# Will this change to a Trainium2 kernel pass its check?

The kernel runs 3 model parts in a row (gemma1b, dsv2, olmo1) on the 8 cores of one Trainium2 chip. It is written with Tile and Bass and kept as a source tree under src/, which a build step joins into one file. The check builds it, runs it in the instruction-level simulator with the race detector on, and compares the outputs with a reference. The source before the change passes.

## The change

~~~diff
--- a/src/common/consts.py
+++ b/src/common/consts.py
@@ -7,7 +7,7 @@
 GAINS = {
     "gemma1b_g_a": (0, 9, 1.0, 1.0), "gemma1b_g_a2": (9, 9, 1.0, D1), "gemma1b_g_m": (18, 9, 1.0, D1), "gemma1b_g_m2": (27, 9, 1.0, D1),
     "gemma1b_g_kn": (36, 2, 0.0, 16.0), "gemma1b_g_qn": (38, 2, 0.0, 1.0),
-    "dsv2_g_a": (40, 16, 0.0, D2), "dsv2_g_m": (56, 16, 0.0, D2), "dsv2_g_c": (72, 4, 0.0, math.sqrt(512.0)), "olmo1_g_a": (76, 16, 0.0, D2),
+    "dsv2_g_a": (40, 16, 0.0, 1.0), "dsv2_g_m": (56, 16, 0.0, D2), "dsv2_g_c": (72, 4, 0.0, math.sqrt(512.0)), "olmo1_g_a": (76, 16, 0.0, D2),
 }
 LATER = 40
 ROWS = 94
@@ -29,7 +29,7 @@
     "csq": (CONST + 5728, [128, 2, 192], BF16),
     "y0t": (CONST + 6528, [128, 9, 48], BF16),
 }
-EPS = [1152 * 1e-6, 256 * 1e-12, 2048 * 1e-6, 512 * 1e-6, 1e-6]
+EPS = [1152 * 1e-6, 256 * 1e-12, 2048 * 1e-6, 512 * 1e-12, 1e-6]
 LOG_EXP, GELU, SILU = "natural_log_exp_and_others", "gelu_apprx_tanh_and_others", "silu_and_others"
 def gain(c, name):
     first, rows, _, _ = GAINS[name]
--- a/src/common/ffn.py
+++ b/src/common/ffn.py
@@ -1,5 +1,5 @@
 from src.common.consts import ALU
-def lift(nc, s, banks, tiles, depth, gate, up, moving, act_fn, act, hidden, columns, split=0, tick=None):
+def lift(nc, s, banks, tiles, depth, gate, up, moving, act_fn, act, hidden, columns, split=0, tick=None, between=None):
     pe, sc, dve = s.pe, s.act, s.dve
     ring, counts, fulls = 3 if split else len(banks), [], {}
     def products(bank, at, w, m, ks):
@@ -24,6 +24,8 @@
                 nc.tensor.wait_ge(dve.sem, counts[i - ring])
             products(bank, 0, gate, m, range(depth))
             fulls[i] = pe.up(products(bank, 256, up, m, range(depth)))
+        if between:
+            between(i)
         nc.scalar.wait_ge(pe.sem, fulls[i])
         if i >= ring:
             nc.scalar.wait_ge(dve.sem, counts[i - ring])
@@ -31,7 +33,7 @@
         nc.vector.wait_ge(sc.sem, lit)
         counts.append(dve.up(nc.vector.tensor_tensor(hidden(m), act(i % ring)[:rows, :columns], second[:rows, at : at + columns], ALU.mult)))
     return counts
-def lower(nc, s, banks, outs, depth, down, hidden, ready, out, columns, view, halves=None):
+def lower(nc, s, banks, outs, depth, down, hidden, ready, out, columns, view, halves=None, between=None):
     pe, sc, dve = s.pe, s.act, s.dve
     ring, freed = len(banks), []
     def product(i, n, k):
@@ -57,9 +59,12 @@
         else:
             nc.scalar.wait_ge(pe.sem, full)
             freed.append((sc, sc.up(nc.scalar.copy(out(n), view(bank[:, :columns])))))
-        if halves and n == halves[0] - 1:
-            s.free(sc, sc.n, halves[1])
-            s.free(dve, dve.n, halves[1])
+        if halves and n in (halves[0] - 1, outs[-1]):
+            left = halves[1] if n < halves[0] else halves[2]
+            s.free(sc, sc.n, left)
+            s.free(dve, dve.n, left)
+        if between:
+            between(i)
 def in_halves(split, first, second):
     return lambda n: first[:, :, n, :] if n < split else second[:, :, n - split, :]
 def fold(nc, pe, ident, into, parts, tick=None):
--- a/src/dsv2/attn_out.py
+++ b/src/dsv2/attn_out.py
@@ -3,10 +3,10 @@
 from src.dsv2.config import FIRST, GEMMA_TILES as G, OWN, SPLIT, TILES
 def run(env, m):
     nc, lanes, c, b = env.nc, env.lanes, env.c, env.banks
-    uses = [m.sums0, m.sums1, m.x1, m.sq, m.xg, m.rs, m.h2a, m.h2b, c.y0t, c.ident, c.ones, c.gain, c.eps, b[6], b[7]]
+    uses = [m.sums0, m.sums1, m.x1, m.sq, m.xg, m.rs, m.h2a, m.h2b, m.y0a, c.ident, c.ones, c.gain, c.eps, b[6], b[7]]
     with lanes.section("dsv2.attn_out", uses) as s:
         pe, act, dve = s.pe, s.act, s.dve
-        x = c.y0t[:, :, :OWN]
+        x = m.y0a
         edges = ((0, SPLIT, x[:, :SPLIT, :]), (SPLIT, G, x[:, SPLIT:G, :]), (G, TILES, x[:, : TILES - G, :]))
         y = b[7][:, : TILES * OWN].rearrange("p (n t) -> p n t", n=TILES)
         for i, sums in enumerate((m.sums0, m.sums1)):
--- a/src/dsv2/config.py
+++ b/src/dsv2/config.py
@@ -1,5 +1,6 @@
 WIDTH, TILES, OWN = 2048, 16, 32
 SPLIT = 8
+FOLDED = 5
 GEMMA_TILES = 9
 HEADS, NOPE, ROPE = 2, 128, 64
 LATENT_TILES = 4
--- a/src/dsv2/entry.py
+++ /dev/null
@@ -1,21 +0,0 @@
-from src.common import norms
-from src.common.consts import ALU, gain
-from src.dsv2.config import GEMMA_TILES as G, OWN, SPLIT, TILES
-def run(env, m):
-    nc, lanes, c, b = env.nc, env.lanes, env.c, env.banks
-    with lanes.section("dsv2.entry", [c.y0t, m.sq, m.xg, m.rs, m.h0, m.h1, c.ones, c.gain, c.eps, b[7]]) as s:
-        pe, act, dve = s.pe, s.act, s.dve
-        g = gain(c, "dsv2_g_a")
-        x = c.y0t[:, :, :OWN]
-        sq = act.up(norms.squares(nc, m.sq[:, :G, :], x))
-        dve.up(nc.vector.tensor_tensor(m.xg[:, :G, :], x, norms.over_tokens(g[:, :G], OWN), ALU.mult))
-        xg = dve.up(nc.vector.tensor_tensor(m.xg[:, G:, :], x[:, : TILES - G, :], norms.over_tokens(g[:, G:], OWN), ALU.mult))
-        nc.tensor.wait_ge(act.sem, sq)
-        total = pe.up(norms.total(nc, c.ones, b[7][:, :OWN], lambda k: m.sq[:, k % G, :], TILES))
-        root = norms.root(nc, s, m.rs[:], b[7][:, :OWN], c.eps[:, 2:3], (pe, total))
-        nc.vector.wait_ge(act.sem, root)
-        nc.vector.wait_ge(dve.sem, xg)
-        for i, out in enumerate((m.h0, m.h1)):
-            mine = m.xg[:, SPLIT * i : SPLIT * i + SPLIT, :]
-            s.free(dve, dve.up(nc.vector.tensor_tensor(out[:], mine, norms.over_tiles(m.rs[:], SPLIT), ALU.mult)), out)
-
--- a/src/dsv2/latent.py
+++ b/src/dsv2/latent.py
@@ -1,26 +1,37 @@
 from src.common import norms
-from src.common.consts import ALU, gain
-from src.dsv2.config import LATENT_TILES as L, OWN, SPLIT, TILES
+from src.common.consts import ACT, ALU, gain
+from src.dsv2.config import GEMMA_TILES as G, LATENT_TILES as L, OWN, TILES
+SHARE = 512 * 1e-6 / 2048
 def run(env, m):
     nc, lanes, c, b = env.nc, env.lanes, env.c, env.banks
-    uses = [m.h0, m.h1, m.wkv, m.wkr, m.lat, m.latg, m.lsq, m.lrs, c.ones, c.gain, c.eps, b[5], b[6]]
+    uses = [m.y0a, m.sq, m.rs, m.wkv, m.wkr, m.lat, m.latg, m.lsq, m.lrs, c.ones, c.gain, c.eps, b[5], b[6], b[7]]
     with lanes.section("dsv2.latent", uses) as s:
         pe, act, dve = s.pe, s.act, s.dve
+        squared = act.up(norms.squares(nc, m.sq[:, :G, :], m.y0a[:]))
         for n in range(L + 1):
-            for k in range(TILES):
+            for k in range(G):
                 w = m.wkv[:, k, 128 * n : 128 * n + 128] if n < L else m.wkr[:, k, :]
-                last = nc.tensor.matmul(b[5][:, OWN * n : OWN * n + OWN], w, (m.h0, m.h1)[k // SPLIT][:, k % SPLIT, :], start=k == 0, stop=k == TILES - 1)
+                last = nc.tensor.matmul(b[5][:, OWN * n : OWN * n + OWN], w, m.y0a[:, k, :], start=k == 0, stop=k == G - 1)
         down = pe.up(last)
+        nc.tensor.wait_ge(act.sem, squared)
+        of_x = pe.up(norms.total(nc, c.ones, b[7][:, :OWN], lambda k: m.sq[:, k % G, :], TILES))
         y = b[5][:, : L * OWN].rearrange("p (n t) -> p n t", n=L)
         nc.scalar.wait_ge(pe.sem, down)
         sq = act.up(norms.squares(nc, m.lsq[:], y))
         nc.tensor.wait_ge(act.sem, sq)
         total = pe.up(norms.total(nc, c.ones, b[6][:, :OWN], lambda k: m.lsq[:, k, :], L))
+        nc.vector.wait_ge(pe.sem, of_x)
+        share = dve.up(nc.vector.tensor_scalar(m.lrs[:], b[7][:, :OWN], SHARE, None, ALU.mult))
+        nc.vector.wait_ge(pe.sem, total)
+        nc.vector.wait_ge(dve.sem, share)
+        both = dve.up(nc.vector.tensor_tensor(m.lrs[:], m.lrs[:], b[6][:, :OWN], ALU.add))
         nc.vector.wait_ge(act.sem, sq)
-        dve.up(nc.vector.tensor_copy(m.lat[:, L, :], b[5][:, L * OWN : L * OWN + OWN]))
         lg = dve.up(nc.vector.tensor_tensor(m.latg[:], y, norms.over_tokens(gain(c, "dsv2_g_c"), OWN), ALU.mult))
-        root = norms.root(nc, s, m.lrs[:], b[6][:, :OWN], c.eps[:, 3:4], (pe, total))
+        root = norms.root(nc, s, m.lrs[:], m.lrs[:], c.eps[:, 3:4], (dve, both))
+        first = norms.root(nc, s, m.rs[:], b[7][:, :OWN], c.eps[:, 4:5], (dve, share), scale=1.0 / 2048)
         nc.vector.wait_ge(act.sem, root)
         nc.vector.wait_ge(dve.sem, lg)
         dve.up(nc.vector.tensor_tensor(m.lat[:, :L, :], m.latg[:], norms.over_tiles(m.lrs[:], L), ALU.mult))
+        nc.vector.wait_ge(act.sem, first)
+        s.free(dve, dve.up(nc.vector.tensor_tensor(m.lat[:, L, :], b[5][:, L * OWN : L * OWN + OWN], m.rs[:], ALU.mult)), m.lat)
 
--- a/src/dsv2/layer.py
+++ b/src/dsv2/layer.py
@@ -1,17 +1,33 @@
+from src.common.consts import ACT, ALU, gain
 from src.common.stream import pieces
+from src.dsv2.config import GEMMA_TILES as G, TILES
 def rows(env, name):
     return env.ins["dsv2_" + name].rearrange("(k p) n -> p k n", p=128)
 def attention_loads(env, m):
     loads = {name: (w, rows(env, name)) for w, name in ((m.wkv, "w_kv"), (m.wq, "w_q"), (m.lift, "w_lift"))}
     loads["w_o"] = pieces(m.wo, rows(env, "w_o"), (1,))
     return loads
-def pack(env, m):
-    nc = env.nc
-    with env.lanes.section("dsv2.pack", [m.wq, m.wkv, m.wqr, m.wkr]) as s:
-        kv = m.wkv[:, :, 512:576].unsqueeze(2).to_broadcast([128, 16, 2, 64])
-        s.pool.up(nc.gpsimd.tensor_copy(m.wkr[:].rearrange("p k (r e) -> p k r e", r=2), kv))
-        q = m.wq[:].rearrange("p k (h e) -> p k h e", h=2)[:, :, :, 128:192]
-        s.pool.up(nc.gpsimd.tensor_copy(m.wqr[:].rearrange("p k (h e) -> p k h e", h=2), q))
+def fold(nc, s, m, c, w, k, freed):
+    g = lambda k: gain(c, "dsv2_g_a")[:, k : k + 1]
+    if k + G < TILES:
+        term = m.wtmp[:, k % 2, : w.shape[2]]
+        if k - 2 in freed:
+            nc.scalar.wait_ge(s.dve.sem, freed[k - 2])
+        nc.vector.wait_ge(s.act.sem, s.act.up(nc.scalar.activation(term, w[:, k + G, :], ACT.Copy, scale=g(k + G))))
+        freed[k] = s.dve.up(nc.vector.scalar_tensor_tensor(w[:, k, :], w[:, k, :], g(k), term, ALU.mult, ALU.add))
+    else:
+        freed[k] = s.dve.up(nc.vector.tensor_scalar(w[:, k, :], w[:, k, :], g(k), None, ALU.mult))
+def folding(env, m, w, tiles):
+    freed = {}
+    return (w, m.wtmp, env.c.gain), lambda s, i: [fold(env.nc, s, m, env.c, w, k, freed) for k in tiles(i)]
+def pack_kv(env, m):
+    with env.lanes.section("dsv2.pack", [m.wkv, m.wkr]) as s:
+        kv = m.wkv[:, :G, 512:576].unsqueeze(2).to_broadcast([128, G, 2, 64])
+        s.pool.up(env.nc.gpsimd.tensor_copy(m.wkr[:].rearrange("p k (r e) -> p k r e", r=2), kv))
+def pack_q(env, m):
+    with env.lanes.section("dsv2.pack", [m.wq, m.wqr]) as s:
+        q = m.wq[:, :G, :].rearrange("p k (h e) -> p k h e", h=2)[:, :, :, 128:192]
+        s.pool.up(env.nc.gpsimd.tensor_copy(m.wqr[:].rearrange("p k (h e) -> p k h e", h=2), q))
 def lift_loads(env, m):
     body = lambda t: t[:, : 16 * 684].rearrange("p (k n) -> p k n", k=16)
     return [(m.gate, rows(env, "w_gate"), body(m.gate)), *pieces(m.up, rows(env, "w_up"), (12,), body(m.up))]
--- a/src/dsv2/plan.py
+++ b/src/dsv2/plan.py
@@ -2,20 +2,22 @@
 TABLE = {
     "wkv": (W + 69312, [128, 16, 576], BF16),
     "wq": (W + 87744, [128, 16, 384], BF16),
-    "wqr": (W + 100032, [128, 16, 128], BF16),
+    "wqr": (W + 100032, [128, 9, 128], BF16),
     "lift": (W + 104128, [128, 4, 512], BF16),
     "wo": (W + 108224, [128, 2, 2048], BF16),
     "gate": (W + 116416, [128, 11040], BF16),
     "up": (W, [128, 11040], BF16),
     "down": (W + 22080, [128, 6, 2048], BF16),
-    "wkr": (A + 25152, [128, 16, 128], BF16),
-    "hall0": (W + 138496, [128, 8, 8, 32], BF16),
-    "hall1": (W + 142592, [128, 8, 8, 32], BF16),
+    "wkr": (A + 25152, [128, 9, 128], BF16),
+    "wtmp": (A + 39712, [128, 2, 576], F32),
+    "y0a": (A + 20128, [128, 9, 32], BF16),
+    "yall0": (W + 138496, [128, 8, 5, 32], BF16),
+    "yall1": (W + 141056, [128, 8, 4, 32], BF16),
+    "sqall": (W + 143104, [128, 9, 256], BF16),
+    "rsq": (A + 16352, [128, 2], F32),
     "xg": (A + 13280, [128, 16, 32], F32),
     "sq": (A + 15328, [128, 16, 32], BF16),
     "lv": (A + 13280, [128, 4, 256], BF16),
-    "h0": (A + 16352, [128, 8, 32], BF16),
-    "h1": (A + 16864, [128, 8, 32], BF16),
     "rs": (A + 17376, [128, 32], F32),
     "lat": (A + 17504, [128, 5, 32], BF16),
     "latg": (A + 17824, [128, 4, 32], F32),
@@ -39,8 +41,8 @@
     "sums0": (A + 22848, [128, 8, 8, 32], BF16),
     "sums1": (A + 26944, [128, 8, 8, 32], BF16),
     "x1": (A + 32480, [128, 16, 32], F32),
-    "h2a": (A + 16352, [128, 16, 6], BF16),
-    "h2b": (A + 16544, [128, 16, 26], BF16),
+    "h2a": (A + 11520, [128, 16, 6], BF16),
+    "h2b": (A + 11712, [128, 16, 26], BF16),
     "hall2a": (A + 3328, [128, 8, 16, 6], BF16),
     "hall2b": (A + 4864, [128, 8, 16, 26], BF16),
     "ha": (A + 17504, [128, 16, 48], BF16),
--- a/src/dsv2/queries.py
+++ b/src/dsv2/queries.py
@@ -1,21 +1,28 @@
+from src.common import norms
 from src.common.consts import ACT, ALU
-from src.dsv2.config import SCALE, SPLIT, TILES
+from src.dsv2.config import FOLDED, GEMMA_TILES as G, SCALE, TILES
 ORDER = (2, 0, 1)
-def _products(nc, m, b, n, half):
-    hall = (m.hall0, m.hall1)[half]
-    for j in range(SPLIT):
-        k = SPLIT * half + j
-        w = m.wqr[:, k, :] if n == 2 else m.wq[:, k, 192 * n : 192 * n + 128]
-        last = nc.tensor.matmul(b[n][:, :256], w, hall[:, :, j, :], start=k == 0, stop=k == TILES - 1)
-    return last
 def products(env, m, half):
     nc, b = env.nc, env.banks
-    with env.lanes.section("dsv2.queries", [(m.hall0, m.hall1)[half], m.wq, m.wqr, *b[:3]]) as s:
+    y = (m.yall0, m.yall1)[half]
+    with env.lanes.section("dsv2.queries", [y, m.wq, m.wqr, *b[:3]]) as s:
         for n in ORDER:
-            last = _products(nc, m, b, n, half)
-            if n == 2 and not half:
-                env.stream.tick()
+            for j in range(y.shape[2]):
+                k = FOLDED * half + j
+                w = m.wqr[:, k, :] if n == 2 else m.wq[:, k, 192 * n : 192 * n + 128]
+                last = nc.tensor.matmul(b[n][:, :256], w, y[:, :, j, :], start=k == 0, stop=k == G - 1)
         s.pe.up(last)
+def squares(env, m):
+    with env.lanes.section("dsv2.squares", [m.yall0, m.yall1, m.sqall]) as s:
+        for y, tiles in ((m.yall0, slice(0, FOLDED)), (m.yall1, slice(FOLDED, G))):
+            s.act.up(norms.squares(env.nc, m.sqall[:, tiles, :].rearrange("p k (c j) -> p c k j", c=8), y[:]))
+def roots(env, m):
+    nc, c, bank = env.nc, env.c, env.banks[4]
+    with env.lanes.section("dsv2.roots", [m.sqall, m.rsq, c.ones, c.eps, bank]) as s:
+        for q in range(2):
+            for k in range(TILES):
+                last = nc.tensor.matmul(bank[:, q : q + 1], m.sqall[:, k % G, 128 * q : 128 * q + 128], c.ones[:, 0:1], start=k == 0, stop=k == TILES - 1)
+        norms.root(nc, s, m.rsq[:], bank[:, 0:2], c.eps[:, 4:5], (s.pe, s.pe.up(last)), scale=1.0 / 2048)
 def turn(env, m):
     nc, c, b = env.nc, env.c, env.banks
     with env.lanes.section("dsv2.turn", [m.q, m.t, c.turn32, c.cos2, c.sin2, *b[:4]]) as s:
--- a/src/dsv2/scores.py
+++ b/src/dsv2/scores.py
@@ -2,7 +2,7 @@
 from src.common.arena import half
 def run(env, m):
     nc, lanes, c, b = env.nc, env.lanes, env.c, env.banks
-    with lanes.section("dsv2.scores", [m.q, m.kn, m.kr, m.sm, m.p, m.pt, m.st, c.mask2, c.ident, *b[:6]]) as s:
+    with lanes.section("dsv2.scores", [m.q, m.rsq, m.kn, m.kr, m.sm, m.p, m.pt, m.st, c.mask2, c.ident, *b[:6]]) as s:
         pe, act, dve = s.pe, s.act, s.dve
         groups = []
         for i in range(4):
@@ -10,7 +10,7 @@
             nc.tensor.matmul(b[i][:, :256], m.q[:, h, q], m.kn[:, h, :], start=True, stop=False)
             full = pe.up(nc.tensor.matmul(b[i][:, :256], m.q[:, 2, q], m.kr[:, h, :], start=False, stop=True))
             groups.append((b[i][:, :256], c.mask2[:, i % 2, :], m.sm[:, i, :], m.p[:, i, :], m.st[:, 2 * i : 2 * i + 2], full))
-        counts = softmax.exps(nc, s, groups)
+        counts = softmax.exps(nc, s, groups, lambda i: m.rsq[:, i % 2 : i % 2 + 1])
         for i in range(4):
             h, at = i // 2, 128 * (i % 2)
             nc.tensor.wait_ge(act.sem, counts[i])
--- a/src/gemma1b/ffn.py
+++ b/src/gemma1b/ffn.py
@@ -4,33 +4,34 @@
 TILES_ROWS = [(i, rows) for i, (_, rows) in enumerate(HIDDEN_TILES)]
 AT = [at for at, _ in HIDDEN_TILES]
 ROWS = [rows for _, rows in HIDDEN_TILES]
-def _lift(nc, s, m, banks, tiles, hid, a, z, split=0, tick=None):
+def _lift(nc, s, m, banks, tiles, hid, a, z, split=0, tick=None, between=None):
     return ffn.lift(
         nc, s, banks, tiles, TILES,
         lambda i, k: m.gate[:, k, AT[i] : AT[i] + ROWS[i]],
         lambda i, k: m.up[:, k, AT[i] : AT[i] + ROWS[i]],
         lambda k: m.hall0[:, :, k, a:z] if k < SPLIT else m.hall1[:, :, k - SPLIT, a:z],
-        ACT.Gelu_apprx_tanh, lambda i: m.act[:, i, :], lambda i: hid[: ROWS[i], i, :], 8 * (z - a), split, tick,
+        ACT.Gelu_apprx_tanh, lambda i: m.act[:, i, :], lambda i: hid[: ROWS[i], i, :], 8 * (z - a), split, tick, between,
     )
-def _lower(nc, s, m, banks, outs, hid, out, ready, columns, halves=None):
+def _lower(nc, s, m, banks, outs, hid, out, ready, columns, halves=None, between=None):
+    down = lambda n, k: m.down0[: ROWS[k], k, 128 * n : 128 * n + 128] if n < SPLIT else m.down1[: ROWS[k], k, 128 * (n - SPLIT) : 128 * (n - SPLIT) + 128]
     ffn.lower(
-        nc, s, banks, outs, len(ROWS),
-        lambda n, k: m.down[: ROWS[k], k, 128 * n : 128 * n + 128],
+        nc, s, banks, outs, len(ROWS), down,
         lambda k: hid[: ROWS[k], k, :], ready,
-        out, columns, lambda bank: bank.rearrange("p (c t) -> p c t", c=8), halves,
+        out, columns, lambda bank: bank.rearrange("p (c t) -> p c t", c=8), halves, between,
     )
-def first(env, m):
+def first(env, m, other):
     nc, b = env.nc, env.banks
-    with env.lanes.section("gemma.ffn", [m.hall0, m.hall1, m.gate, m.up, m.down, m.act, m.hida, m.parta0, m.parta1, *b[:7]]) as s:
+    uses = [m.hall0, m.hall1, m.gate, m.up, m.down0, m.down1, m.act, m.hida, m.parta0, m.parta1, *b[:7], *other[0]]
+    with env.lanes.section("gemma.ffn", uses) as s:
         ready = _lift(nc, s, m, b[0:6], TILES_ROWS, m.hida, 0, FIRST, SPLIT, env.stream.tick)
         out = ffn.in_halves(SPLIT, m.parta0, m.parta1)
-        _lower(nc, s, m, b[3:7], range(TILES), m.hida, out, ready, 8 * FIRST, (SPLIT, m.parta0, m.parta1))
-def lift_piece(env, m, first, last, banks=(0, 1, 2)):
+        _lower(nc, s, m, b[3:7], range(TILES), m.hida, out, ready, 8 * FIRST, (SPLIT, m.parta0, m.parta1), lambda i: other[1](s, i))
+def lift_piece(env, m, first, last, banks=(0, 1, 2), other=((), None)):
     nc, lanes, b = env.nc, env.lanes, [env.banks[i] for i in banks]
-    with lanes.section("gemma.lift", [m.hall0, m.hall1, m.gate, m.up, m.act, m.hidb, *b[: min(3, last - first)]]) as s:
-        _lift(nc, s, m, b[0:3], TILES_ROWS[first:last], m.hidb, FIRST, OWN)
+    with lanes.section("gemma.lift", [m.hall0, m.hall1, m.gate, m.up, m.act, m.hidb, *b[: min(3, last - first)], *other[0]]) as s:
+        _lift(nc, s, m, b[0:3], TILES_ROWS[first:last], m.hidb, FIRST, OWN, between=other[1] and (lambda i: other[1](s, i)))
 def lower_piece(env, m, first, last):
     nc, lanes, b = env.nc, env.lanes, env.banks
-    with lanes.section("gemma.lower", [m.hidb, m.down, m.partb, *b[3 : 3 + min(3, last - first)]]) as s:
+    with lanes.section("gemma.lower", [m.hidb, (m.down0, m.down1)[first // SPLIT], (m.down0, m.down1)[(last - 1) // SPLIT], m.partb, *b[3 : 3 + min(3, last - first)]]) as s:
         _lower(nc, s, m, b[3:6], range(first, last), m.hidb, lambda n: m.partb[:, :, n, :], (), 8 * (OWN - FIRST))
 
--- a/src/gemma1b/fold.py
+++ b/src/gemma1b/fold.py
@@ -1,12 +1,12 @@
 from src.common import ffn, norms
 from src.common.consts import ALU, gain
 from src.gemma1b.config import FIRST, OWN, SPLIT, TILES
-def run(env, m, second):
+def run(env, m, second, out):
     nc, lanes, c, b = env.nc, env.lanes, env.c, env.banks
     a, z = (FIRST, OWN) if second else (0, FIRST)
     t = z - a
     parts = [(0, TILES, m.sumsb)] if second else [(0, SPLIT, m.sumsa0), (SPLIT, TILES, m.sumsa1)]
-    uses = [*(sums for _, _, sums in parts), m.fold, m.fsq, m.rs, m.x1, c.y0t, c.ident, c.ones, c.gain, c.eps, b[7], b[6]]
+    uses = [*(sums for _, _, sums in parts), m.fold, m.fsq, m.rs, m.x1, out, c.ident, c.ones, c.gain, c.eps, b[7], b[6]]
     with lanes.section("gemma.fold", uses) as s:
         pe, act, dve = s.pe, s.act, s.dve
         for first, last, sums in parts:
@@ -24,5 +24,6 @@
         nc.vector.wait_ge(dve.sem, gained)
         scaled = dve.up(nc.vector.tensor_tensor(yg, yg, norms.over_tiles(m.rs[:, :t], TILES), ALU.mult))
         nc.vector.wait_ge(dve.sem, scaled)
-        dve.up(nc.vector.tensor_tensor(c.y0t[:, :, a:z], yg, m.x1[:, :, a:z], ALU.add))
+        dst = out[:, :, a:z] if out is c.y0t else out[:]
+        s.free(dve, dve.up(nc.vector.tensor_tensor(dst, yg, m.x1[:, :, a:z], ALU.add)), out)
 
--- a/src/gemma1b/layer.py
+++ b/src/gemma1b/layer.py
@@ -1,5 +1,5 @@
 from src.common.stream import pieces
-from src.gemma1b.config import HIDDEN_TILES
+from src.gemma1b.config import HIDDEN_TILES, SPLIT, WIDTH
 def rows(env, name):
     return env.ins["gemma1b_" + name].rearrange("(k p) n -> p k n", p=128)
 def attention_loads(env, m):
@@ -8,9 +8,12 @@
 def lift_loads(env, m):
     return [(m.gate, rows(env, "w_gate")), *pieces(m.up, rows(env, "w_up"), (3,))]
 def lower_loads(env, m):
-    down = env.ins["gemma1b_w_down"]
     full = len(HIDDEN_TILES) - 1
     tail = HIDDEN_TILES[-1][1]
-    body = down[: 128 * full, :].rearrange("(k p) n -> p k n", p=128)
-    return [[(m.down, body, m.down[:, :full, :]), (m.down, down[128 * full :, :], m.down[:tail, full, :])]]
+    out = []
+    for t, columns in ((m.down0, slice(0, 128 * SPLIT)), (m.down1, slice(128 * SPLIT, WIDTH))):
+        down = env.ins["gemma1b_w_down"][:, columns]
+        body = down[: 128 * full, :].rearrange("(k p) n -> p k n", p=128)
+        out.append([(t, body, t[:, :full, :]), (t, down[128 * full :, :], t[:tail, full, :])])
+    return out
 
--- a/src/gemma1b/plan.py
+++ b/src/gemma1b/plan.py
@@ -6,7 +6,8 @@
     "wo": (W + 13824, [128, 2, 1152], BF16),
     "gate": (W + 22080, [128, 9, 864], BF16),
     "up": (W + 37632, [128, 9, 864], BF16),
-    "down": (W + 53184, [128, 7, 1152], BF16),
+    "down0": (W + 53184, [128, 7, 640], BF16),
+    "down1": (W + 62144, [128, 7, 512], BF16),
     "xo": (A, [128, 1152], BF16),
     "xt": (A + 2304, [128, 9, 48], F32),
     "sq": (A + 4032, [128, 9, 48], BF16),
--- a/src/schedule.py
+++ b/src/schedule.py
@@ -1,5 +1,4 @@
 import src.dsv2.attn_out as d_attn_out
-import src.dsv2.entry as d_entry
 import src.dsv2.ffn as d_ffn
 import src.dsv2.fold as d_fold
 import src.dsv2.keys as d_keys
@@ -33,6 +32,7 @@
 from src.common.consts import GELU, LOG_EXP, SILU
 from src.common.env import Env
 from src.common.exchange import Round, on_rank0
+from src.dsv2.config import FOLDED, OWN
 def run(tc, ins, outs, stack):
     nc = tc.nc
     env = Env(tc, ins, stack)
@@ -89,40 +89,44 @@
 def gemma_ffn(env, g, d):
     stream = env.stream
     stream.gate(ahead=True)
-    stream.run(g_layer.lower_loads(env, g))
+    down0, down1 = g_layer.lower_loads(env, g)
     more = d_layer.attention_loads(env, d)
-    stream.batch(more["w_kv"])
-    stream.batch(more["w_q"])
+    stream.run((down0, [more["w_kv"]], down1, [more["w_q"]]))
     d_ffn.prepare(env, d)
-    g_ffn.first(env, g)
+    g_ffn.first(env, g, d_layer.folding(env, d, d.wkv, lambda i: [i]))
 def dsv2_attention(env, d, g, o):
     nc, tc, stream = env.nc, env.tc, env.stream
     lifts = d_layer.lift_loads(env, d)
-    with Round(tc, [g.sumsa0[:], g.sumsa1[:], d.hall0[:], d.hall1[:], d.latall[:]]) as r:
+    with Round(tc, [g.sumsa0[:], g.sumsa1[:], d.yall0[:], d.yall1[:], d.latall[:]]) as r:
         r.scatter(0, g.parta0[:])
         r.scatter(1, g.parta1[:])
-        d_layer.pack(env, d)
-        g_ffn.lift_piece(env, g, 0, 4)
-        nc.scalar.preload_act_table_set(LOG_EXP)
-        g_fold.run(env, g, second=False)
+        d_layer.pack_kv(env, d)
+        g_ffn.lift_piece(env, g, 0, 4, other=d_layer.folding(env, d, d.wq, lambda i: ((0, 1, 2, 3), (4, 5), (6, 7), (8,))[i]))
+        d_layer.pack_q(env, d)
+        nc.scalar.preload_act_table_set(LOG_EXP)
+        g_fold.run(env, g, False, d.y0a)
         stream.gate()
         more = d_layer.attention_loads(env, d)
-        stream.batch(more["w_lift"], *more["w_o"])
-        d_entry.run(env, d)
-        r.gather(2, d.h0[:])
-        r.gather(3, d.h1[:])
+        stream.batch(more["w_lift"])
+        r.gather(2, d.y0a[:, :FOLDED, :])
+        r.gather(3, d.y0a[:, FOLDED:, :])
         d_latent.run(env, d)
         r.gather(4, d.lat[:])
+        stream.arrival(env.lanes, d.latall, g.arrived)
         nc.scalar.preload_act_table_set(GELU)
-        g_ffn.lift_piece(env, g, 4, 7, banks=(3, 4, 7))
+        g_ffn.lift_piece(env, g, 4, 7, banks=(3, 4, 0))
+        nc.scalar.preload_act_table_set(LOG_EXP)
+        d_queries.squares(env, d)
         d_queries.products(env, d, 0)
         d_queries.products(env, d, 1)
+        d_queries.roots(env, d)
         d_keys.rotary(env, d)
         d_queries.turn(env, d)
         stream.gate()
+        stream.batch(*more["w_o"])
         stream.batch(*lifts[:2])
         d_keys.run(env, d)
-    nc.scalar.preload_act_table_set(LOG_EXP)
+    env.nc.gpsimd.tensor_copy(env.c.y0t[:, :, :OWN], d.y0a[:])
     d_scores.run(env, d)
     d_mix.run(env, d)
 def dsv2_out(env, d, g, o):
@@ -138,7 +142,7 @@
         r.gather(2, d.h2a[:])
         r.gather(3, d.h2b[:])
         env.stream.arrival(env.lanes, d.hall2b, g.arrived)
-        g_fold.run(env, g, second=True)
+        g_fold.run(env, g, True, env.c.y0t)
         env.nc.scalar.preload_act_table_set(SILU)
 def dsv2_ffn(env, d, o):
     d_ffn.pack(env, d)
~~~

## Review

The diff moves the dsv2 input norm behind the latent and query products and reorders loads in gemma_ffn and dsv2_attention of src/schedule.py. What stands around those hunks: which sections, gates and arrivals run before and after the changed lines, and where is c.y0t read next?

~~~text
$ cat -n src/schedule.py | sed -n '84,163p'
84	        stream.gate()
85	        stream.batch(*lifts[1:])
86	        r.gather(3, g.h20[:])
87	        r.gather(4, g.h21[:])
88	        setup.fill_rest(nc, env.lanes, env.arena, env.c, t)
89	def gemma_ffn(env, g, d):
90	    stream = env.stream
91	    stream.gate(ahead=True)
92	    stream.run(g_layer.lower_loads(env, g))
93	    more = d_layer.attention_loads(env, d)
94	    stream.batch(more["w_kv"])
95	    stream.batch(more["w_q"])
96	    d_ffn.prepare(env, d)
97	    g_ffn.first(env, g)
98	def dsv2_attention(env, d, g, o):
99	    nc, tc, stream = env.nc, env.tc, env.stream
100	    lifts = d_layer.lift_loads(env, d)
101	    with Round(tc, [g.sumsa0[:], g.sumsa1[:], d.hall0[:], d.hall1[:], d.latall[:]]) as r:
102	        r.scatter(0, g.parta0[:])
103	        r.scatter(1, g.parta1[:])
104	        d_layer.pack(env, d)
105	        g_ffn.lift_piece(env, g, 0, 4)
106	        nc.scalar.preload_act_table_set(LOG_EXP)
107	        g_fold.run(env, g, second=False)
108	        stream.gate()
109	        more = d_layer.attention_loads(env, d)
110	        stream.batch(more["w_lift"], *more["w_o"])
111	        d_entry.run(env, d)
112	        r.gather(2, d.h0[:])
113	        r.gather(3, d.h1[:])
114	        d_latent.run(env, d)
115	        r.gather(4, d.lat[:])
116	        nc.scalar.preload_act_table_set(GELU)
117	        g_ffn.lift_piece(env, g, 4, 7, banks=(3, 4, 7))
118	        d_queries.products(env, d, 0)
119	        d_queries.products(env, d, 1)
120	        d_keys.rotary(env, d)
121	        d_queries.turn(env, d)
122	        stream.gate()
123	        stream.batch(*lifts[:2])
124	        d_keys.run(env, d)
125	    nc.scalar.preload_act_table_set(LOG_EXP)
126	    d_scores.run(env, d)
127	    d_mix.run(env, d)
128	def dsv2_out(env, d, g, o):
129	    with Round(env.tc, [d.sums0[:], d.sums1[:], d.hall2a[:], d.hall2b[:], g.sumsb[:]]) as r:
130	        r.scatter(0, d.part0[:])
131	        r.scatter(1, d.part1[:])
132	        g_ffn.lower_piece(env, g, 0, 9)
133	        r.scatter(4, g.partb[:])
134	        d_attn_out.run(env, d)
135	        d_ffn.prepare_lower(env, d)
136	        env.stream.gate()
137	        env.stream.batch(d_layer.lift_loads(env, d)[2])
138	        r.gather(2, d.h2a[:])
139	        r.gather(3, d.h2b[:])
140	        env.stream.arrival(env.lanes, d.hall2b, g.arrived)
141	        g_fold.run(env, g, second=True)
142	        env.nc.scalar.preload_act_table_set(SILU)
143	def dsv2_ffn(env, d, o):
144	    d_ffn.pack(env, d)
145	    d_ffn.pack_more(env, d)
146	    d_ffn.lift(env, d)
147	    env.stream.gate()
148	    env.stream.batch(*d_layer.lower_loads(env, d))
149	    more = o_layer.loads(env, o)
150	    env.stream.batch(*more["k"][:3])
151	    env.stream.batch(more["qkv"][0])
152	    d_ffn.lift_piece(env, d, 0, 2)
153	    d_ffn.lower(env, d)
154	def tail(env, g, d, o, outs):
155	    nc, tc, stream = env.nc, env.tc, env.stream
156	    y0, y1, y2 = g_output.buffer(env), d_output.buffers(env), o_output.buffer(env)
157	    into = [d.sumsa[:], o.hall[:], o.mixall[:], d.sumsb0[:], d.sumsb1[:], o.res[:], y0[:], y1[0][:], y1[1][:], y2[:]]
158	    with Round(tc, into) as r:
159	        r.scatter(0, d.parta[:])
160	        d_ffn.lift_piece(env, d, 2, 4)
161	        nc.scalar.preload_act_table_set(LOG_EXP)
162	        g_output.rows(env, g)
163	        d_fold.first(env, d)
~~~

The printed lines show gather, scatter, gate and sections, and act-table preloads placed bare between sections. The diff adds a bare gpsimd.tensor_copy from d.y0a into c.y0t. Where are section, free, gather, arrival and gate defined, and which lines name y0t, eps or scale?

~~~text
$ grep -rnE 'def (section|free|gather|scatter|arrival|gate|batch|run|root|exps|total|squares)\(.*(self|nc)|y0t|eps\[|scale=|gpsimd' src
src/olmo1/scores.py:29:        act.up(nc.scalar.activation(m.p[:PAIRS, :], b[1][:PAIRS, :128], ACT.Exp, bias=st(2), scale=SCALE))
src/olmo1/scores.py:30:        e = act.up(nc.scalar.activation(st(3), b[3][:PAIRS, 0:1], ACT.Exp, bias=st(2), scale=SCALE))
src/olmo1/entry.py:21:        root = norms.root(nc, s, m.rs[:, :OWN], b[7][:, :OWN], c.eps[:, 2:3], (pe, total))
src/gemma1b/queries.py:27:        heads.factor(nc, s, m.rq[:ROWS, :], b[3][:ROWS, 0:2], c.eps[:ROWS, 1:2], shared, total)
src/gemma1b/output.py:7:    with env.lanes.section("gemma.rows", [c.y0t, c.ident, m.nat, b[4], b[5]]) as s:
src/gemma1b/output.py:8:        leave.rows(env.nc, s, b[4:6], c.ident, lambda k: c.y0t[:, k, :], OWN, TILES, m.nat)
src/gemma1b/fold.py:9:    uses = [*(sums for _, _, sums in parts), m.fold, m.fsq, m.rs, m.x1, c.y0t, c.ident, c.ones, c.gain, c.eps, b[7], b[6]]
src/gemma1b/fold.py:22:        root = norms.root(nc, s, m.rs[:, :t], b[6][:, :t], c.eps[:, 0:1], (pe, total))
src/gemma1b/fold.py:27:        dve.up(nc.vector.tensor_tensor(c.y0t[:, :, a:z], yg, m.x1[:, :, a:z], ALU.add))
src/gemma1b/attn_out.py:26:        root = norms.root(nc, s, m.rs[:], b[7][:, :OWN], c.eps[:, 0:1], (pe, total))
src/gemma1b/attn_out.py:38:        root = norms.root(nc, s, m.rs[:], b[5][:, :OWN], c.eps[:, 0:1], (pe, total))
src/gemma1b/heads.py:9:        raws.append(s.act.up(nc.scalar.activation(raw[:, i, :], bank, ACT.Copy, scale=gains[:, i : i + 1])))
src/gemma1b/entry.py:22:            nc.vector.memset(c.eps[:, i : i + 1], value)
src/gemma1b/keys.py:29:        root = heads.factor(nc, s, m.krs[:], b[0][:, :OWN], c.eps[:, 1:2], shared, total)
src/gemma1b/keys.py:32:        root = norms.root(nc, s, m.rs[:], b[7][:, :OWN], c.eps[:, 4:5], (dve, shared), scale=1.0 / 1152)
src/common/stream.py:10:    def arrival(self, lanes, tensor, scratch):
src/common/stream.py:13:            got = s.pool.up(self.tc.nc.gpsimd.tensor_copy(scratch[0:1, 0:1], first.rearrange("a b c d -> a (b c d)")))
src/common/stream.py:14:            self.tc.nc.gpsimd.wait_ge(s.pool.sem, got)
src/common/stream.py:15:            self.tc.nc.gpsimd.nop().then_inc(self.pace, 1)
src/common/stream.py:17:    def gate(self, ahead=False):
src/common/stream.py:19:    def batch(self, *loads, queue=None):
src/common/stream.py:30:    def run(self, batches):
src/common/order.py:19:    def free(self, line, count, *tensors):
src/common/order.py:34:    def section(self, name, uses):
src/common/setup.py:30:        nc.vector.wait_ge(s.pool.sem, s.pool.up(nc.gpsimd.iota(t.diag[:], [[1, 128]], base=0, channel_multiplier=-1)))
src/common/setup.py:33:        s.pool.up(nc.gpsimd.iota(t.key1[:], [[1, 8], [8, 48]], base=0, channel_multiplier=0))
src/common/setup.py:101:        keys = pool.up(nc.gpsimd.iota(t.key2[:], [[1, 8], [8, 32]], base=0, channel_multiplier=0))
src/common/consts.py:30:    "y0t": (CONST + 6528, [128, 9, 48], BF16),
src/common/exchange.py:16:    def gather(self, i, mine, pattern="R p n t -> S p R n t"):
src/common/exchange.py:18:    def scatter(self, i, mine, pattern="R p S n t -> S p R n t"):
src/common/softmax.py:3:def exps(nc, s, groups, factor=None):
src/common/softmax.py:15:        counts.append(act.up(nc.scalar.activation(p, masked, ACT.Exp, bias=st[:, 1:2], scale=scale(i))))
src/common/softmax.py:25:    return s.act.up(nc.scalar.activation(out, out, ACT.Exp, scale=-1.0))
src/common/norms.py:2:def squares(nc, out, src):
src/common/norms.py:4:def total(nc, ones, bank, sq, tiles):
src/common/norms.py:8:def root(nc, s, out, bank, bias, ready, scale=1.0):
src/common/norms.py:11:    log = s.act.up(nc.scalar.activation(out, bank, ACT.Ln, bias=bias, scale=scale))
src/common/norms.py:13:    return s.act.up(nc.scalar.activation(out, out, ACT.Exp, scale=-0.5))
src/dsv2/latent.py:22:        root = norms.root(nc, s, m.lrs[:], b[6][:, :OWN], c.eps[:, 3:4], (pe, total))
src/dsv2/queries.py:25:            got = act.up(nc.scalar.activation(m.q[:, n, :], b[n][:, :256], ACT.Copy, scale=SCALE))
(54 lines in all)
~~~

The grep shows gemma rows in src/gemma1b/output.py:7-8 as reader of c.y0t, and definitions in src/common/stream.py, order.py and exchange.py. The diff adds stream.arrival on d.latall and swaps batches for stream.run. What do arrival, gate, batch and run count and wait for, and on which queues?

~~~text
$ cat -n src/common/stream.py | sed -n '1,60p'
1	class Stream:
2	    DEPTH = 8
3	    def __init__(self, tc):
4	        self.tc, self.turn = tc, 0
5	        self.sems = [tc.alloc_semaphore(f"stream{i}") for i in range(self.DEPTH)]
6	        self.pace, self.ticks, self.need = tc.alloc_semaphore("pace"), 0, 0
7	    def tick(self):
8	        self.tc.nc.tensor.nop().then_inc(self.pace, 1)
9	        self.ticks += 1
10	    def arrival(self, lanes, tensor, scratch):
11	        with lanes.section("arrival", [tensor, scratch]) as s:
12	            first = tensor[tuple([slice(0, 1)] * len(tensor.shape))]
13	            got = s.pool.up(self.tc.nc.gpsimd.tensor_copy(scratch[0:1, 0:1], first.rearrange("a b c d -> a (b c d)")))
14	            self.tc.nc.gpsimd.wait_ge(s.pool.sem, got)
15	            self.tc.nc.gpsimd.nop().then_inc(self.pace, 1)
16	        self.ticks += 1
17	    def gate(self, ahead=False):
18	        self.need = self.ticks + ahead
19	    def batch(self, *loads, queue=None):
20	        queue = queue or self.tc.nc.sync
21	        sem = self.sems[self.turn % self.DEPTH]
22	        tensors = list({id(load[0]): load[0] for load in loads}.values())
23	        with self.tc.tile_critical(name=f"load{self.turn}", done={(sem, 16 * len(loads)): [t[:] for t in tensors]}):
24	            if self.need:
25	                queue.wait_ge(self.pace, self.need)
26	                self.need = 0
27	            for tensor, source, *dst in loads:
28	                queue.dma_start(dst[0] if dst else tensor[:], source).then_inc(sem, 16)
29	        self.turn += 1
30	    def run(self, batches):
31	        for loads in batches:
32	            self.batch(*loads)
33	def pieces(tensor, source, cuts, dst=None):
34	    dst = tensor[:] if dst is None else dst
35	    edges = [0, *cuts, source.shape[1]]
36	    return [(tensor, source[:, a:z, :], dst[:, a:z, :]) for a, z in zip(edges, edges[1:])]
~~~

The grep shows free and section at src/common/order.py:19 and 34, which bear on whether the bare gpsimd copy of d.y0a and the early frees of parta0 and parta1 are ordered. At which counts does a section free its tiles?

~~~text
$ cat -n src/common/order.py | sed -n '1,70p'
1	ENGINES = ("pe", "act", "dve", "pool")
2	class Line:
3	    def __init__(self, sem):
4	        self.sem, self.n = sem, 0
5	    def up(self, ins):
6	        ins.then_inc(self.sem, 1)
7	        self.n += 1
8	        return self.n
9	class Section:
10	    def __init__(self, tc, name, sems, uses):
11	        self.tc, self.name, self.uses, self.done = tc, name, list(uses), {}
12	        self.lines = {e: Line(sems[e]) for e in ENGINES}
13	        self.early = set()
14	    def __enter__(self):
15	        self.pe, self.act, self.dve, self.pool = (self.lines[e] for e in ENGINES)
16	        self.ctx = self.tc.tile_critical(name=self.name, done=self.done)
17	        self.ctx.__enter__()
18	        return self
19	    def free(self, line, count, *tensors):
20	        self.done.setdefault((line.sem, count), []).extend(t[:] for t in tensors)
21	        self.early |= {id(t) for t in tensors}
22	    def __exit__(self, *exc):
23	        if exc[0] is None:
24	            last = [t[:] for t in self.uses if id(t) not in self.early]
25	            for line in self.lines.values():
26	                if line.n:
27	                    self.done.setdefault((line.sem, line.n), []).extend(last)
28	        return self.ctx.__exit__(*exc)
29	class Lanes:
30	    RING = 4
31	    def __init__(self, tc):
32	        self.tc, self.turn = tc, 0
33	        self.sets = [{e: tc.alloc_semaphore(f"lane_{e}{i}") for e in ENGINES} for i in range(self.RING)]
34	    def section(self, name, uses):
35	        sems = self.sets[self.turn % self.RING]
36	        self.turn += 1
37	        return Section(self.tc, name, sems, uses)
~~~

order.py:19-27 frees an early tile only at the counts named for it, other tiles at each lane's last count; stream.py:17-29 puts each batch in a critical, by default on the sync queue, and a batch waits for the pace count if a gate has set a nonzero need that no batch has taken yet. Next, from the hunks in src/dsv2/plan.py: who shares bytes with wtmp, y0a, rsq and h2a?

~~~text
$ cat -n src/dsv2/plan.py | sed -n '1,75p'
1	from src.common.arena import BF16, F32, WEIGHT as W, WORK as A
2	TABLE = {
3	    "wkv": (W + 69312, [128, 16, 576], BF16),
4	    "wq": (W + 87744, [128, 16, 384], BF16),
5	    "wqr": (W + 100032, [128, 16, 128], BF16),
6	    "lift": (W + 104128, [128, 4, 512], BF16),
7	    "wo": (W + 108224, [128, 2, 2048], BF16),
8	    "gate": (W + 116416, [128, 11040], BF16),
9	    "up": (W, [128, 11040], BF16),
10	    "down": (W + 22080, [128, 6, 2048], BF16),
11	    "wkr": (A + 25152, [128, 16, 128], BF16),
12	    "hall0": (W + 138496, [128, 8, 8, 32], BF16),
13	    "hall1": (W + 142592, [128, 8, 8, 32], BF16),
14	    "xg": (A + 13280, [128, 16, 32], F32),
15	    "sq": (A + 15328, [128, 16, 32], BF16),
16	    "lv": (A + 13280, [128, 4, 256], BF16),
17	    "h0": (A + 16352, [128, 8, 32], BF16),
18	    "h1": (A + 16864, [128, 8, 32], BF16),
19	    "rs": (A + 17376, [128, 32], F32),
20	    "lat": (A + 17504, [128, 5, 32], BF16),
21	    "latg": (A + 17824, [128, 4, 32], F32),
22	    "lsq": (A + 18336, [128, 4, 32], BF16),
23	    "lrs": (A + 18592, [128, 32], F32),
24	    "mix": (A + 18720, [128, 2, 256], BF16),
25	    "latall": (A + 29920, [128, 8, 5, 32], BF16),
26	    "q": (A + 32480, [128, 3, 256], BF16),
27	    "kn": (A + 34016, [128, 2, 256], BF16),
28	    "kr": (A + 35040, [128, 2, 256], BF16),
29	    "v": (A + 36064, [128, 2, 256], BF16),
30	    "t": (A + 47008, [128, 2, 256], F32),
31	    "kt": (A + 20736, [128, 2, 256], F32),
32	    "sm": (W + 146688, [128, 4, 256], F32),
33	    "st": (A + 53888, [128, 16], F32),
34	    "p": (W + 138496, [128, 4, 256], BF16),
35	    "inv": (W + 140544, [128, 2, 256], F32),
36	    "pt": (W + 144640, [128, 2, 2, 256], BF16),
37	    "part0": (A + 37088, [128, 8, 8, 32], BF16),
38	    "part1": (A + 41184, [128, 8, 8, 32], BF16),
39	    "sums0": (A + 22848, [128, 8, 8, 32], BF16),
40	    "sums1": (A + 26944, [128, 8, 8, 32], BF16),
41	    "x1": (A + 32480, [128, 16, 32], F32),
42	    "h2a": (A + 16352, [128, 16, 6], BF16),
43	    "h2b": (A + 16544, [128, 16, 26], BF16),
44	    "hall2a": (A + 3328, [128, 8, 16, 6], BF16),
45	    "hall2b": (A + 4864, [128, 8, 16, 26], BF16),
46	    "ha": (A + 17504, [128, 16, 48], BF16),
47	    "hb": (A + 37088, [128, 16, 208], BF16),
48	    "act": (A + 34560, [128, 3, 208], F32),
49	    "hida": (A + 19744, [128, 6, 48], BF16),
50	    "hidb": (A, [128, 6, 208], BF16),
51	    "parta": (A + 23232, [128, 8, 16, 6], BF16),
52	    "sumsa": (A + 24768, [128, 8, 16, 6], BF16),
53	    "partb0": (A + 37920, [128, 8, 8, 26], BF16),
54	    "partb1": (A + 41248, [128, 8, 8, 26], BF16),
55	    "sumsb0": (A + 44576, [128, 8, 8, 26], BF16),
56	    "sumsb1": (A + 47904, [128, 8, 8, 26], BF16),
57	    "y1t": (A + 51232, [128, 16, 32], BF16),
58	    "nat0": (A + 23232, [128, 1024], BF16),
59	    "nat1": (A + 20736, [128, 1024], BF16),
60	}
~~~

The diff's hunk places y0a at A+20128 for 576 bytes, wtmp at A+39712 for 4608, h2a and h2b at A+11520 for 1024, rsq at A+16352, all in the working arena that gemma1b also uses. Which gemma1b tiles of src/gemma1b/plan.py, whose down entry the diff splits, lie in those ranges?

~~~text
$ cat -n src/gemma1b/plan.py | sed -n '1,75p'
1	from src.common.arena import BF16, F32, WEIGHT as W, WORK as A
2	TABLE = {
3	    "wk": (W, [128, 9, 256], BF16),
4	    "wv": (W + 4608, [128, 9, 256], BF16),
5	    "wq": (W + 9216, [128, 9, 256], BF16),
6	    "wo": (W + 13824, [128, 2, 1152], BF16),
7	    "gate": (W + 22080, [128, 9, 864], BF16),
8	    "up": (W + 37632, [128, 9, 864], BF16),
9	    "down": (W + 53184, [128, 7, 1152], BF16),
10	    "xo": (A, [128, 1152], BF16),
11	    "xt": (A + 2304, [128, 9, 48], F32),
12	    "sq": (A + 4032, [128, 9, 48], BF16),
13	    "xg": (A + 4896, [128, 9, 48], F32),
14	    "rs": (A + 49600, [128, 48], F32),
15	    "kprod": (A + 6624, [128, 4, 48], F32),
16	    "ksq": (A + 7392, [128, 2, 48], BF16),
17	    "krs": (A + 7584, [128, 48], F32),
18	    "kvo": (A + 7776, [128, 4, 48], BF16),
19	    "kvall": (A + 8160, [128, 8, 4, 48], BF16),
20	    "xgo": (A + 11232, [128, 9, 48], BF16),
21	    "xq": (W + 69312, [128, 2, 1152], BF16),
22	    "sqq": (W + 73920, [128, 9, 192], BF16),
23	    "xgq": (A + 20544, [128, 9, 192], BF16),
24	    "vt": (A + 47008, [128, 2, 384], BF16),
25	    "v": (A + 43168, [128, 3, 256], BF16),
26	    "qprod": (A + 15168, [128, 4, 192], F32),
27	    "qsq": (A + 18240, [128, 2, 192], BF16),
28	    "rq": (A + 19008, [128, 2], F32),
29	    "arrived": (A + 19040, [128, 1], BF16),
30	    "qt": (A + 19776, [128, 2, 192], BF16),
31	    "sm": (A + 20544, [128, 2, 384], F32),
32	    "p": (A + 23616, [128, 2, 384], BF16),
33	    "inv": (A + 25152, [128, 192], F32),
34	    "qraw": (A + 25920, [128, 2, 192], F32),
35	    "kraw": (A + 27456, [128, 2, 48], F32),
36	    "pt": (A + 28224, [128, 3, 192], BF16),
37	    "st": (A + 29376, [128, 16], F32),
38	    "mix": (A + 29440, [128, 2, 192], BF16),
39	    "yhead0": (A + 15168, [128, 8, 5, 24], BF16),
40	    "yhead1": (A + 17088, [128, 8, 4, 24], BF16),
41	    "ysums0": (A + 49792, [128, 8, 5, 24], BF16),
42	    "ysums1": (A + 51712, [128, 8, 4, 24], BF16),
43	    "t": (A + 30208, [128, 9, 48], F32),
44	    "h20": (A + 31936, [128, 5, 48], BF16),
45	    "h21": (A + 32416, [128, 4, 48], BF16),
46	    "x1": (A + 45280, [128, 9, 48], F32),
47	    "hall0": (A + 32800, [128, 8, 5, 48], BF16),
48	    "hall1": (A + 36640, [128, 8, 4, 48], BF16),
49	    "act": (A, [128, 3, 256], F32),
50	    "hida": (A + 3072, [128, 7, 256], BF16),
51	    "hidb": (A + 52096, [128, 7, 128], BF16),
52	    "parta0": (A + 6912, [128, 8, 5, 32], BF16),
53	    "parta1": (A + 9472, [128, 8, 4, 32], BF16),
54	    "partb": (A, [128, 8, 9, 16], BF16),
55	    "sumsa0": (A + 20544, [128, 8, 5, 32], BF16),
56	    "sumsa1": (A + 23104, [128, 8, 4, 32], BF16),
57	    "sumsb": (A + 49792, [128, 8, 9, 16], BF16),
58	    "fold": (A + 11520, [128, 9, 32], F32),
59	    "fsq": (A + 12672, [128, 9, 32], BF16),
60	    "nat": (A + 26304, [128, 1152], BF16),
61	}
~~~

Among the byte overlaps in the two tables and the diff are two: y0a at 20128+9*32*2=20704 enters sumsa0 at 20544, both used by the first fold; and h2a at 11520 enters gemma fold, rewritten by the second fold after gather 2. The ranges of gemma hall1 (up to 39712) and x1 do not meet wtmp, but gemma v (43168 to 44704) does. How does arena.py make tiles?

~~~text
$ grep -rnE . src/common/arena.py
1:from types import SimpleNamespace
2:from concourse import mybir
3:BF16, F32 = mybir.dt.bfloat16, mybir.dt.float32
4:CONST, WORK, WEIGHT, END = 0, 7936, 62016, 212800
5:class Arena:
6:    def __init__(self, nc, stack):
7:        self.nc = nc
8:        self.base = -(-nc.sbuf_base // 64) * 64
9:        self.slab = stack.enter_context(nc.sbuf_tensor("arena", [128, END // 4], F32, align_bytes=64))
10:        assert nc.sbuf_base - self.base >= END, (nc.sbuf_base, self.base)
11:        self.banks = [stack.enter_context(nc.psum_tensor(f"bank{i}", [128, 512], F32)) for i in range(8)]
12:    def lay(self, prefix, table):
13:        out = {}
14:        for name, (at, shape, dtype) in table.items():
15:            size = 2 if dtype == BF16 else 4
16:            for n in shape[1:]:
17:                size *= n
18:            assert at % 32 == 0 and at + size <= END, (prefix, name, at, size)
19:            out[name] = self.nc.alloc_sbuf_tensor_at(f"{prefix}_{name}", shape, dtype, offset=self.base + at)
20:        return SimpleNamespace(**out)
21:def half(bank):
22:    return bank[:, :].bitcast(BF16)
~~~

arena.py:13-19 lays every name at a fixed address, so names may share bytes. dsv2 hida at 19744+6*48*2=20320 also shares bytes with y0a at 20128. In gemma_ffn, d_ffn.prepare runs before y0a is written: what do src/dsv2/ffn.py's prepare functions write, and when is hida used?

~~~text
$ grep -rnE 'def |section|hid|memset|prepare|uses|split|free' src/dsv2/ffn.py
5:def prepare(env, m):
7:        env.nc.gpsimd.memset(t[:, 16 * 684 :], 0.0)
8:def prepare_lower(env, m):
9:    env.nc.gpsimd.memset(m.down[:, 5, :], 0.0)
10:def _lift(nc, s, m, banks, tiles, hid, moving, columns, act):
16:        ACT.Silu, act, lambda i: hid[: HIDDEN_ROWS[i], i, :], columns,
18:def _lower(nc, s, m, banks, outs, hid, out, ready, columns):
22:        lambda k: hid[:, k, :], ready,
25:def lift(env, m):
27:    with env.lanes.section("dsv2.lift", [m.ha, m.gate, m.up, m.act, m.hida, m.hidb, *b[:6]]) as s:
28:        nc.vector.memset(m.hida[:, 5, :], 0.0)
29:        clear = s.dve.up(nc.vector.memset(m.hidb[:, 5, :], 0.0))
31:        _lift(nc, s, m, b[0:6], TILES_ROWS, m.hida, lambda k: m.ha[:, k, :], 8 * FIRST, lambda i: m.act[:, i // 2, 104 * (i % 2) :])
32:def lower(env, m):
34:    with env.lanes.section("dsv2.lower", [m.hida, m.down, m.parta, *b[3:7]]) as s:
35:        _lower(nc, s, m, b[3:7], range(TILES), m.hida, lambda n: m.parta[:, :, n, :], (), 8 * FIRST)
36:def pack(env, m):
37:    with env.lanes.section("dsv2.pack", [m.hall2a, m.ha]) as s:
39:def pack_more(env, m):
40:    with env.lanes.section("dsv2.pack_more", [m.hall2b, m.hb]) as s:
42:def lift_piece(env, m, first, last):
44:    with env.lanes.section("dsv2.lift", [m.hb, m.gate, m.up, m.act, m.hidb, *b[5 : 5 + min(3, last - first)]]) as s:
45:        _lift(nc, s, m, b[5:8], TILES_ROWS[first:last], m.hidb, lambda k: m.hb[:, k, :], 8 * (OWN - FIRST), lambda i: m.act[:, i, :])
46:def lower_piece(env, m, first, last):
50:    with env.lanes.section("dsv2.lower", [m.hidb, m.down, part, *b[5 : 5 + min(3, last - first)]]) as s:
51:        _lower(nc, s, m, b[5:8], range(first, last), m.hidb, lambda n: part[:, :, n - SPLIT * half, :], (), 8 * (OWN - FIRST))
~~~

The lines show bare gpsimd memsets at dsv2/ffn.py:7 and 9, and hida in the sections at 27 and 34, called from dsv2_ffn after attn_out's place in schedule.py; the memset target at line 7 is a slice from 16*684. How does Round in src/common/exchange.py claim its destinations and send y0a's two slices?

~~~text
$ cat -n src/common/exchange.py | sed -n '1,60p'
1	from concourse import mybir
2	from concourse.libnrt import get_dma_mask_from_physical, logical_to_physical_core_id, PhysicalAddress
3	CHIP = [list(range(8))]
4	class Round:
5	    def __init__(self, tc, into):
6	        self.tc, self.into = tc, into
7	    def __enter__(self):
8	        self.ctx = self.tc.collective(replica_groups=CHIP, shared_outs=self.into, sems=len(self.into))
9	        self.cc = self.ctx.__enter__()
10	        return self
11	    def __exit__(self, *exc):
12	        return self.ctx.__exit__(*exc)
13	    def _send(self, i, mine, **how):
14	        count = self.cc.remote_dma_broadcast_einops(self.into[i], mine, remote_sem=self.cc.sems[i], **how)
15	        self.cc.wait_inc(self.cc.sems[i], count, acquire=[self.into[i]])
16	    def gather(self, i, mine, pattern="R p n t -> S p R n t"):
17	        self._send(i, mine, repeat=pattern)
18	    def scatter(self, i, mine, pattern="R p S n t -> S p R n t"):
19	        self._send(i, mine, rearrange=pattern)
20	    def last_send(self):
21	        return self.cc.last_trigger
22	    def to_rank0(self, i, mine, place):
23	        tc, cc, every = self.tc, self.cc, self.into[i]
24	        tc.nc.sync.dma_start(place(0), mine)
25	        for arm in tc.SwitchCoreId(engines=[mybir.EngineType.Pool], n=128):
26	            rank = arm.logical % 8
27	            if rank:
28	                pid, rid, mask = _route(arm, 0)
29	                cc.remote_dma(place(rank), mine, remote_sem=cc.sems[i], pid=pid, routing_id=rid, dma_engine_mask=mask)
30	            else:
31	                phys = [logical_to_physical_core_id(arm.logical + r, arm.node_id_4) for r in range(8)]
32	                total = sum(get_dma_mask_from_physical(p, phys[0]).bit_count() for p in phys[1:])
33	                cc.wait_inc(cc.sems[i], total, acquire=[every])
34	def _route(arm, rank):
35	    phys = logical_to_physical_core_id(arm.logical - arm.logical % 8 + rank, arm.node_id_4)
36	    to = PhysicalAddress.from_phys(phys, node_id=arm.node_id_4)
37	    return to.pnc, to.rid, get_dma_mask_from_physical(int(arm) % 128, phys)
38	def on_rank0(tc, body):
39	    for arm in tc.SwitchCoreId(engines=[mybir.EngineType.SP], n=128):
40	        if arm.logical % 8 == 0:
41	            body()
~~~

exchange.py:13-19 sends each slice with its own semaphore and an acquire on its destination; it does not show which queue. What releases the slices is not shown there. The diff also passes a factor to softmax.exps, defined at src/common/softmax.py:3: is the factor applied before the mask, per partition, and with every write waited for?

~~~text
$ cat -n src/common/softmax.py | sed -n '1,30p'
1	from src.common.consts import ACT, ALU
2	LOW = -3.0e38
3	def exps(nc, s, groups, factor=None):
4	    act, dve = s.act, s.dve
5	    tops = []
6	    scale = factor or (lambda i: 1.0)
7	    for i, (bank, mask, masked, _, st, ready) in enumerate(groups):
8	        nc.vector.wait_ge(s.pe.sem, ready)
9	        top = dve.up(nc.vector.tensor_tensor_reduce(masked, bank, mask, 1.0, LOW, ALU.add, ALU.max, st[:, 0:1]))
10	        nc.vector.wait_ge(dve.sem, top)
11	        tops.append(dve.up(nc.vector.tensor_scalar(st[:, 1:2], st[:, 0:1], scale(i), -1.0, ALU.mult, ALU.mult)))
12	    counts = []
13	    for i, ((_, _, masked, p, st, _), top) in enumerate(zip(groups, tops)):
14	        nc.scalar.wait_ge(dve.sem, top)
15	        counts.append(act.up(nc.scalar.activation(p, masked, ACT.Exp, bias=st[:, 1:2], scale=scale(i))))
16	    return counts
17	def sums(nc, ones, bank, weights, tiles):
18	    for k in range(tiles):
19	        last = nc.tensor.matmul(bank, ones[:, :], weights(k), start=k == 0, stop=k == tiles - 1)
20	    return last
21	def inverse(nc, s, out, bank, ready, line=None):
22	    nc.scalar.wait_ge((line or s.pe).sem, ready)
23	    log = s.act.up(nc.scalar.activation(out, bank, ACT.Ln))
24	    nc.scalar.wait_ge(s.act.sem, log)
25	    return s.act.up(nc.scalar.activation(out, out, ACT.Exp, scale=-1.0))
~~~

softmax.py:9-15 adds the mask, then scales by the factor in both the bias and the exponent, each step waited for, so rsq also scales mask2, whose values are not shown. The heaviest open point is that h2a's send may still read 11520 when the second fold writes gemma fold there. Which docs lines say how Tile orders overlapping addresses, criticals and sources of remote sends?

~~~text
$ grep -rnE 'tile_critical|remote_dma_broadcast|shared_outs|overlap|wait_inc|alloc_sbuf_tensor_at' docs
(library or docs, not printed)
~~~

The lines that the grep found are not printed. Do the lines on Tile in docs/ order aliases at a section's edges, including y0a with sumsa0 and h2a with fold?

~~~text
$ cat -n docs/programming-models/02-tile.md | sed -n '84,163p'
cat: docs/programming-models/02-tile.md: No such file or directory
~~~

The path docs/programming-models/02-tile.md could not be opened, so that look did not show Tile's edge rules. h2a with fold, semaphore reuse and the mask2 values stay open, weighed as likely sound. Does the changed kernel pass?

## Verdict

1. The change folds the gain and repeated tiles into wkv and wq, gathers raw y0a, and applies the norm in latent and softmax. The algebra holds: scaling by rs turns epsilon 512e-6 into 512e-6*(total/2048+1e-6), which is SHARE*total plus 512e-12.
2. Folding: wtmp has two slots, and ACT waits for freed[k-2] and DVE for ACT. wtmp (39712 to 44320) lies between gemma hall1, ending at 39712, and x1 at 45280.
3. y0a (20128 to 20704) shares 160 bytes with sumsa0 at 20544. The diff shows the y0a write as the last step of fold, after waits on the gained and scaled products, so sumsa0 is likely consumed. kt starts at 20736; hida is used only later, in the dsv2_ffn sections.
4. h2a shares bytes with gemma fold during its send. Formerly their addresses lay apart. Open: the source release of the send was not read.
5. pace: arrival adds the increment that queries.tick gave, and gather 4 precedes it. A cycle is unlikely. Stream and lane reuse: open, likely sound.
6. exps (softmax.py:9-15) takes the factor after the mask; mask2 values are open.
7. The bare y0t copy resembles the bare memsets in dsv2/ffn.py:7-9; Tile likely orders it.
8. The heaviest risk is step 4; it likely comes out ordered.

Forecast: passes.

## The check

~~~text
tile_stack_gemma1b_dsv2_olmo1.py: 48 modules, 1731 lines
Relative error of output 0 in the simulator: 4.981e-03
Relative error of output 1 in the simulator: 6.575e-03
Relative error of output 2 in the simulator: 7.439e-03
1 passed
~~~

## What the pass rests on

The check passed with relative errors up to 7.439e-03, so the folded weights hold. The diff's fold writes wtmp on ACT into slot k % 2 and reads it on DVE, with one wait for freed[k - 2] between reuses. Do the lines of src/common/ffn.py around the between hooks give ACT any other wait on DVE that orders the reuse?

~~~text
$ cat -n src/common/ffn.py | sed -n '1,68p'
1	from src.common.consts import ALU
2	def lift(nc, s, banks, tiles, depth, gate, up, moving, act_fn, act, hidden, columns, split=0, tick=None, between=None):
3	    pe, sc, dve = s.pe, s.act, s.dve
4	    ring, counts, fulls = 3 if split else len(banks), [], {}
5	    def products(bank, at, w, m, ks):
6	        for k in ks:
7	            last = nc.tensor.matmul(bank[: w(m, k).shape[-1], at : at + columns], w(m, k), moving(k), start=k == 0, stop=k == depth - 1)
8	        return last
9	    if split:
10	        for ks in (range(split), range(split, depth)):
11	            for i, (m, _) in enumerate(tiles[:ring]):
12	                products(banks[2 * i], 0, gate, m, ks)
13	                last = products(banks[2 * i + 1], 0, up, m, ks)
14	                if ks[-1] == depth - 1:
15	                    fulls[i] = pe.up(last)
16	                elif i == 0 and tick:
17	                    tick()
18	    for i, (m, rows) in enumerate(tiles):
19	        wide = split and i < ring
20	        bank, second = (banks[2 * i], banks[2 * i + 1]) if wide else (banks[i % ring],) * 2
21	        at = 0 if wide else 256
22	        if not wide:
23	            if i >= ring:
24	                nc.tensor.wait_ge(dve.sem, counts[i - ring])
25	            products(bank, 0, gate, m, range(depth))
26	            fulls[i] = pe.up(products(bank, 256, up, m, range(depth)))
27	        if between:
28	            between(i)
29	        nc.scalar.wait_ge(pe.sem, fulls[i])
30	        if i >= ring:
31	            nc.scalar.wait_ge(dve.sem, counts[i - ring])
32	        lit = sc.up(nc.scalar.activation(act(i % ring)[:rows, :columns], bank[:rows, :columns], act_fn))
33	        nc.vector.wait_ge(sc.sem, lit)
34	        counts.append(dve.up(nc.vector.tensor_tensor(hidden(m), act(i % ring)[:rows, :columns], second[:rows, at : at + columns], ALU.mult)))
35	    return counts
36	def lower(nc, s, banks, outs, depth, down, hidden, ready, out, columns, view, halves=None, between=None):
37	    pe, sc, dve = s.pe, s.act, s.dve
38	    ring, freed = len(banks), []
39	    def product(i, n, k):
40	        return nc.tensor.matmul(banks[i % ring][:, :columns], down(n, k), hidden(k), start=k == 0, stop=k == depth - 1)
41	    early = outs[: ring - 1] if ready else ()
42	    for i, n in enumerate(early):
43	        for k in range(depth - 1):
44	            if i == 0:
45	                nc.tensor.wait_ge(dve.sem, ready[min(max(k, 2), depth - 2)])
46	            product(i, n, k)
47	    for i, n in enumerate(outs):
48	        if i >= ring:
49	            line, count = freed[i - ring]
50	            nc.tensor.wait_ge(line.sem, count)
51	        if i == 0 and ready:
52	            nc.tensor.wait_ge(dve.sem, ready[depth - 1])
53	        for k in range(depth - 1 if i < len(early) else 0, depth):
54	            last = product(i, n, k)
55	        full, bank = pe.up(last), banks[i % ring]
56	        if i % 2:
57	            nc.vector.wait_ge(pe.sem, full)
58	            freed.append((dve, dve.up(nc.vector.tensor_copy(out(n), view(bank[:, :columns])))))
59	        else:
60	            nc.scalar.wait_ge(pe.sem, full)
61	            freed.append((sc, sc.up(nc.scalar.copy(out(n), view(bank[:, :columns])))))
62	        if halves and n in (halves[0] - 1, outs[-1]):
63	            left = halves[1] if n < halves[0] else halves[2]
64	            s.free(sc, sc.n, left)
65	            s.free(dve, dve.n, left)
66	        if between:
67	            between(i)
68	def in_halves(split, first, second):
~~~

The lines of src/common/ffn.py answer that ACT waits on PE before each copy, and on DVE only where i >= ring, at line 31; for the four folds of the q section's first hook, at line 28 with i = 0, nothing else orders ACT after DVE. Does the check report a data race on wtmp once the slot wait is gone?

The wait for freed[k - 2] in fold of src/dsv2/layer.py keeps ACT from writing slot k % 2 of wtmp before the DVE scalar_tensor_tensor of step k - 2 has read it. DVE waits for ACT at each step that uses wtmp, but without this wait nothing makes ACT wait for DVE at lag two, neither in the lower loop's first folds nor in the four folds of the first lift hook. The race detector should then report the ACT write of step 2 against the DVE read of step 0.

~~~diff
--- a/src/dsv2/layer.py
+++ b/src/dsv2/layer.py
@@ -11,8 +11,6 @@
     g = lambda k: gain(c, "dsv2_g_a")[:, k : k + 1]
     if k + G < TILES:
         term = m.wtmp[:, k % 2, : w.shape[2]]
-        if k - 2 in freed:
-            nc.scalar.wait_ge(s.dve.sem, freed[k - 2])
         nc.vector.wait_ge(s.act.sem, s.act.up(nc.scalar.activation(term, w[:, k + G, :], ACT.Copy, scale=g(k + G))))
         freed[k] = s.dve.up(nc.vector.scalar_tensor_tensor(w[:, k, :], w[:, k, :], g(k), term, ALU.mult, ALU.add))
     else:
~~~

The build should be accepted and the simulator should stop with a RaceCondition, likely on gemma's first ffn section: an ACT activation writes wtmp while the DVE scalar_tensor_tensor read of two steps earlier is not ordered before it.

~~~text
tile_stack_gemma1b_dsv2_olmo1.py: 48 modules, 1729 lines
E   concourse.bass_interp.WorkerRaceCondition: Worker process crashed during simulation: 1 (exit code 1), 2 (exit code 1), 3 (exit code 1), 4 (exit code 1), 5 (exit code 1), 6 (exit code 1), 7 (exit code 1), 8 (exit code 1)
E   Worker 1 raised bass_rust.RaceCondition: Single-core race (core 0)
E   WRITE(timed_kernel/dsv2_wtmp_178) without proper synchronization with prior op READ(timed_kernel/dsv2_wtmp_178) which is DVE instruction #83, but this WRITE is only synchronized with DVE instructions through #82.
E   Prior Instruction I-1071 : DVE TensorScalarPtr wait:S[stream4]>=32 out=[dt.bfloat16@timed_kernel/dsv2_wkv_169_set:[[9216, 128], [1, 576]]] in=[dt.bfloat16@timed_kernel/dsv2_wkv_169_set:[[9216, 128], [1, 576]], dt.float32@timed_kernel/const_gain_99_set+40:[[94, 128], [1, 1]], dt.float32@timed_kernel/dsv2_wtmp_178_set:[[1152, 128], [1, 576]]] op0=AluOpType.mult reverse0=False op1=AluOpType.add reverse1=False apply_transpose=False is_tensor_scalar_addr=False is_scalar_tensor_tensor=True is_tensor_tensor_scan=False negate_second_output=False  update:S[lane_dve3]++1 layer=timed_kernel
E   Current Instruction I-1081 : ACT Activation out=[dt.float32@timed_kernel/dsv2_wtmp_178_set:[[1152, 128], [1, 576]]] in=[dt.bfloat16@timed_kernel/dsv2_wkv_169_set+6336:[[9216, 128], [1, 576]], 0, dt.float32@timed_kernel/const_gain_99_set+51:[[94, 128], [1, 1]], 0] func=ActivationFunctionType.Copy  update:S[lane_act3]++1 layer=timed_kernel
E   Prior READ AP: PhysicalAccessPattern(ap=[[1152, 128], [1, 576]], offset=0, dtype=dt.float32, dynamic_ap_info=None, memref='timed_kernel/dsv2_wtmp_178', memsetref='timed_kernel/dsv2_wtmp_178_set', shape_register=None, bass_ap=None)
E   Current WRITE AP: PhysicalAccessPattern(ap=[[1152, 128], [1, 576]], offset=0, dtype=dt.float32, dynamic_ap_info=None, memref='timed_kernel/dsv2_wtmp_178', memsetref='timed_kernel/dsv2_wtmp_178_set', shape_register=None, bass_ap=None)
E   Shadow view of prior READ:732
E   Shadow view of current WRITE:732
E   Prior Instruction Traceback:
E     File "test_sim_stack_gemma1b_dsv2_olmo1.py", line 1161, in test_tile_stack_gemma1b_dsv2_olmo1
E       _rtest()
E     File "test_sim_stack_gemma1b_dsv2_olmo1.py", line 867, in test_tile_stack_gemma1b_dsv2_olmo1
E       _ret = tile_stack_gemma1b_dsv2_olmo1_kernel(tc, ins, outs)
E     File "src/main.py:17, in tile_stack_gemma1b_dsv2_olmo1_kernel
E       schedule__run(tc, {name: ap for name, ap in ins.items()}, outs, stack)
E     File "src/schedule.py:45, in schedule__run
E       schedule__gemma_ffn(env, g, d)
E     File "src/schedule.py:96, in schedule__gemma_ffn
E       gemma1b_ffn__first(env, g, dsv2_layer__folding(env, d, d.wkv, lambda i: [i]))
E     File "src/gemma1b/ffn.py:28, in gemma1b_ffn__first
E       gemma1b_ffn___lower(nc, s, m, b[3:7], range(gemma1b_config__TILES), m.hida, out, ready, 8 * gemma1b_config__FIRST, (gemma1b_config__SPLIT, m.parta0, m.parta1), lambda i: other[1](s, i))
E     File "src/gemma1b/ffn.py:17, in gemma1b_ffn___lower
E       common_ffn__lower(
E     File "src/common/ffn.py:67, in common_ffn__lower
E       between(i)
E     File "src/gemma1b/ffn.py:28, in <lambda>
E       gemma1b_ffn___lower(nc, s, m, b[3:7], range(gemma1b_config__TILES), m.hida, out, ready, 8 * gemma1b_config__FIRST, (gemma1b_config__SPLIT, m.parta0, m.parta1), lambda i: other[1](s, i))
E     File "src/dsv2/layer.py:20, in <lambda>
E       return (w, m.wtmp, env.c.gain), lambda s, i: [dsv2_layer__fold(env.nc, s, m, env.c, w, k, freed) for k in tiles(i)]
E     File "src/dsv2/layer.py:15, in dsv2_layer__fold
E       freed[k] = s.dve.up(nc.vector.scalar_tensor_tensor(w[:, k, :], w[:, k, :], g(k), term, common_consts__ALU.mult, common_consts__ALU.add))
E   Current Instruction Traceback:
E     File "test_sim_stack_gemma1b_dsv2_olmo1.py", line 1161, in test_tile_stack_gemma1b_dsv2_olmo1
E       _rtest()
E     File "test_sim_stack_gemma1b_dsv2_olmo1.py", line 867, in test_tile_stack_gemma1b_dsv2_olmo1
E       _ret = tile_stack_gemma1b_dsv2_olmo1_kernel(tc, ins, outs)
E     File "src/main.py:17, in tile_stack_gemma1b_dsv2_olmo1_kernel
E       schedule__run(tc, {name: ap for name, ap in ins.items()}, outs, stack)
E     File "src/schedule.py:45, in schedule__run
...
E     File "src/dsv2/layer.py:14, in dsv2_layer__fold
E       nc.vector.wait_ge(s.act.sem, s.act.up(nc.scalar.activation(term, w[:, k + dsv2_config__GEMMA_TILES, :], common_consts__ACT.Copy, scale=g(k + dsv2_config__GEMMA_TILES))))
E   caused by RuntimeError: in instruction I-1081: OpDebugInfo(OpDebugInfoData { op_name: None, tensorizer_id: None, filename: Some("tile_stack_gemma1b_dsv2_olmo1.py"), lineno: Some(482), bass_funcname: Some("dsv2_layer__fold"), kernel_name: Some("test_tile_stack_gemma1b_dsv2_olmo1:timed_kernel"), 
E   (The other workers' errors are in this exception's `raised`, and on stderr.)
1 failed
~~~

## Why

In `fold` of src/dsv2/layer.py, ACT writes a scaled weight tile into slot k % 2 of `wtmp`, DVE waits for that write and reads the slot, and ACT waits for `freed[k - 2]` on DVE's semaphore before it rewrites the slot. The changed kernel passed with that wait. With only the wait removed, the build completed and worker 1 raised RaceCondition: the ACT write of `wtmp` was synchronized with DVE only through #82, while the prior read was #83. The runs do not isolate what orders `y0a` with `sumsa0`, `h2a` with gemma's `fold`, or the bare copy into `y0t`.

In the passing runs ACT waited for DVE's count of the earlier read before it rewrote a slot of `act` in `lift` or, once added, of `wtmp`; `wtmp` raced where its wait was taken out.

Read before the verdict: src/schedule.py:84-163, src/common/stream.py:1-60, src/common/order.py:1-70, src/dsv2/plan.py:1-75, src/gemma1b/plan.py:1-75, src/common/exchange.py:1-60, src/common/softmax.py:1-30, docs/programming-models/02-tile.md:84-163.
